# Will this change to a Trainium2 kernel pass its check?

The kernel runs 3 model parts in a row (whispd, granmoe, helium) on the 8 cores of one Trainium2 chip. It is written with Tile and Bass and kept as a source tree under src/, which a build step joins into one file. The check builds it, runs it in the instruction-level simulator with the race detector on, and compares the outputs with a reference. The source before the change passes.

## The change

~~~diff
--- a/src/common/exchange.py
+++ b/src/common/exchange.py
@@ -6,6 +6,8 @@
 class Exchange:
     def __init__(self, k, cc, dsts):
         self.k, self.cc, self.dsts = k, cc, dsts
+    def meet(self):
+        self.cc.wait_entry_barrier(synchronizes=self.dsts)
     def broadcast(self, name, src, hold=False, **pattern):
         [dst], sems = self.dsts, self.cc.sems
         inc = self.cc.remote_dma_broadcast_einops(dst, src, remote_sem=sems[ARRIVED], local_sem=sems[SENT], **pattern)
--- a/src/granmoe/loads.py
+++ b/src/granmoe/loads.py
@@ -1,4 +1,4 @@
-from src.common.stream import Gate, Load
+from src.common.stream import Gate, Load, pieces
 def loads(k, parts):
     names = {"g": "gate", "u": "up", "d": "down"}
     for part in parts.split():
@@ -6,7 +6,7 @@
             yield Gate(part[1:-1])
             continue
         src = k.ins[f"granmoe_w_{names[part[0]]}"][int(part[1]), :, :].rearrange("(k p) f -> p k f", p=128)
-        yield Load("w" + part, src)
+        yield from pieces("w" + part, src)
 def gates(k):
     yield Load("gates", k.ins["granmoe_gates"][:, :])
 
--- a/src/helium/plan.py
+++ b/src/helium/plan.py
@@ -6,15 +6,15 @@
     Buf("hwk", (128, DT, E), BF16, "g_in", "h_qkv"),
     Buf("hwv", (128, DT, E), BF16, "g_in", "h_qkv"),
     Buf("hwo", (128, DT, OUT), BF16, "g_in", "h_out"),
-    Buf("kpast", (PAST, B, E), BF16, "w_mix1", "g_mix"),
+    Buf("kpast", (PAST, B, E), BF16, "g_in", "g_mix"),
     Buf("vpast", (PAST, B, E), BF16, "g_in", "h_attn"),
     Buf("kT", (E, B, PAST), BF16, "g_mix", "h_attn"),
     Buf("trig", (2, 64), BF16, "w_in", "g_exp"),
-    Buf("trig2", (2, 128), BF16, "w_down", "w_down"),
-    Buf("trig_col", (128, 2), F32, "w_down", "w_down"),
-    Buf("swap", (128, 128), F32, "w_down", "w_down"),
-    Buf("turn", (128, 128), F32, "w_down", "h_qkv"),
-    Buf("ones_f", (128, 128), F32, "w_down", "h_attn"),
+    Buf("trig2", (2, 128), BF16, "w_sum", "w_sum"),
+    Buf("trig_col", (128, 2), F32, "w_sum", "w_sum"),
+    Buf("swap", (128, 128), F32, "w_sum", "w_sum"),
+    Buf("turn", (128, 128), F32, "w_sum", "h_qkv"),
+    Buf("ones_f", (128, 128), F32, "w_sum", "h_attn"),
     Buf("hx", (128, UNIQUE, B), BF16, "h_in", "h_out"),
     Buf("hxg", (128, DT, N), BF16, "h_in", "h_qkv"),
     Buf("hsq", (128, UNIQUE, B), BF16, "h_in", "h_in"),
--- a/src/schedule.py
+++ b/src/schedule.py
@@ -17,15 +17,13 @@
     return [*small, *plan.BUFS, *gplan.BUFS, *hplan.BUFS]
 def loads(k):
     yield from wloads.loads(k)
-    yield Gate("mix1")
-    yield from hloads.past(k, "k")
-    yield Gate("keys")
     yield from wloads.second(k)
     for group in hconfig.VECTORS:
         yield from vectors.loads(k, group)
     yield from gloads.gates(k)
     yield from hloads.trig(k)
-    yield from gloads.loads(k, "g0 u0 [mix2] d0 g1 u1 d1 [low] g2 u2 d2 g3 u3 d3")
+    yield from gloads.loads(k, "g0 u0 d0 g1 u1 d1 g2 u2 d2 g3 u3 d3")
+    yield from hloads.past(k, "k")
     yield from hloads.weights(k, "qkv")
     yield from hloads.past(k, "v")
     yield from hloads.weights(k, "o")
@@ -49,7 +47,6 @@
     for m in ("mix1", "mix2"):
         g.memset(k[m][64:, 1, :], 0.0)
     memory.twice(k)
-    enter.residual(k)
 def self_attention(k, bg):
     with opened(k, k["rx1"][:]) as x:
         late_setup(k)
@@ -59,58 +56,61 @@
         self_attn.run(k, bg)
         k.stage("w_mix1")
         x.gather("mix1", k["mix1"][:], "R p a t -> S p R a t")
-def cross_attention(k, bg):
-    keys, values = ([part(k, j) for j in range(2)] for part in (memory.key_parts, memory.value_parts))
-    with opened(k, *keys[1], *values[1], stream="pair", sends=2) as pair:
-        bg.step(4)
-        pair.to_pair(*keys, memory.ENGINES, 0)
+    enter.residual(k)
+def cross_attention(k, bg, pair, keys, values):
+    bg.step(6)
+    pair.to_pair(*keys, memory.ENGINES, 0)
+    k.vec.widen(wconfig.VECTORS[2], 6)
+    warm.run(k, 8, 6)
+    qkv.clear_queries(k, "cq")
+    k.nc.gpsimd.memset(k["pT2"][:, :, 96:], 0.0)
+    def fill():
+        bg.drain()
         pair.pair_sent("keys", keys[0], memory.ENGINES, 0)
-        k.vec.widen(wconfig.VECTORS[2], 6)
-        qkv.clear_queries(k, "cq")
-        def fill():
-            bg.drain()
-            pair.to_pair(*values, memory.ENGINES, 1)
-        k.stage("w_out1")
-        out_proj.run(k, "rx1", "woA", "woB", "xb1", "x_1", "h2", "h2T", "whispd_g_c", "whispd_b_c", fill)
+        pair.to_pair(*values, memory.ENGINES, 1)
+    k.stage("w_out1")
+    out_proj.run(k, "rx1", "woA", "woB", "xb1", "x_1", "h2", "h2T", "whispd_g_c", "whispd_b_c", fill)
     with opened(k, k["rx2"][:]) as x:
         k.stage("w_cq")
-        k.nc.gpsimd.memset(k["pT2"][:, :, 96:], 0.0)
         cross_attn.queries(k)
-        cross_attn.residual(k)
-        select.run(k)
         k.stage("w_cross")
         cross_attn.run(k)
         pair.pair_sent("values", values[0], memory.ENGINES, 1)
         k.stage("w_mix2")
         x.gather("mix2", k["mix2"][:], "R p a t -> S p R a t")
+    cross_attn.residual(k)
+    ffn.residual(k)
     warm.run(k, 14, 6)
 def feed_forward(k):
     with opened(k, k["rx3"][:]) as x:
         k.stage("w_out2")
-        out_proj.run(k, "rx2", "wcoA", "wcoB", "xb2", "x_2", "h3", "h3T", "whispd_g_m", "whispd_b_m", lambda: warm.run(k, 12, 6))
-        k.nc.scalar.preload_act_table(ACT.Gelu_apprx_tanh)
+        gelu = lambda: k.nc.scalar.preload_act_table(ACT.Gelu_apprx_tanh)
+        out_proj.run(k, "rx2", "wcoA", "wcoB", "xb2", "x_2", "h3", "h3T", "whispd_g_m", "whispd_b_m", lambda: warm.run(k, 12, 6), gelu)
         k.stage("w_up")
         ffn.up(k)
         k.nc.scalar.preload_act_table_set(norms.TABLES)
         k.stage("w_down")
-        k.vec.widen(hconfig.VECTORS[0], 0)
-        rope.make(k, 1)
         ffn.down(k)
         k.stage("w_sum")
         x.gather("low", k["part"][:LOW, :], "R p d -> S p R d")
     with opened(k, k["rx3b"][:], stream="side") as x:
         x.gather("high", k["part"][LOW:, :], "R p d -> S p R d")
-    warm.run(k, 18, 2)
+    select.run(k)
+    k.vec.widen(hconfig.VECTORS[0], 0)
+    rope.make(k, 1)
+    warm.run(k, 16, 2)
 def whispd(k):
     bg = Background(memory.units(k))
-    warm.run(k, 3, 7)
-    found = enter.stats(k)
-    k.stream.advance()
-    enter.run(k, *found)
-    bg.step(3)
-    k.vec.widen(wconfig.VECTORS[1], 4)
+    keys, values = ([part(k, j) for j in range(2)] for part in (memory.key_parts, memory.value_parts))
+    with opened(k, *keys[1], *values[1], stream="pair", sends=2) as pair:
+        warm.run(k, 3, 7)
+        found = enter.stats(k)
+        k.stream.advance()
+        enter.run(k, *found)
+        k.vec.widen(wconfig.VECTORS[1], 4)
+        pair.meet()
     self_attention(k, bg)
-    cross_attention(k, bg)
+    cross_attention(k, bg, pair, keys, values)
     feed_forward(k)
 def granmoe(k):
     with opened(k, k["rx5"][:]) as x:
--- a/src/whispd/ffn.py
+++ b/src/whispd/ffn.py
@@ -1,14 +1,16 @@
 from src.common.dt import ACT, ALU, F32
 from src.common.gemm import chain
-from src.whispd.config import HALF, KT
+from src.whispd.config import GROUPS, HALF, KT
+QUARTER = 1 / GROUPS
+def residual(k):
+    k.nc.gpsimd.tensor_scalar(k["bdown_row"][:], k["bdown_row"][:], QUARTER, None, ALU.mult)
 def up(k):
     nc = k.nc
     for m in range(KT):
         ps = k.banks.tile(m, (128, HALF), F32, "up_ps")
         chain(k, ps[:], ((k["wup"][:, c, m * 128:(m + 1) * 128], k["h3T"][:, c, :]) for c in range(KT)))
         nc.scalar.activation(k["hidT"][:, m, :], ps[:], ACT.Gelu_apprx_tanh, bias=k.vec.col("whispd_b_up", m))
-    nc.gpsimd.tensor_tensor(k["xb3"][:], k["x_2"][:], k["bdown_row"][:], ALU.add)
-    nc.gpsimd.tensor_scalar(k["xb3"][:], k["xb3"][:], 0.25, None, ALU.mult)
+    nc.vector.scalar_tensor_tensor(k["xb3"][:], k["x_2"][:], QUARTER, k["bdown_row"][:], ALU.mult, ALU.add)
 def down(k):
     for n in range(2):
         cols = slice(n * 384, (n + 1) * 384)
--- a/src/whispd/loads.py
+++ b/src/whispd/loads.py
@@ -17,13 +17,13 @@
     yield Load("x2", x[:2 * LOW, :].rearrange("(i t) d -> t i d", i=2), slice(0, LOW))
     yield Load("x2", x[2 * LOW:, :].rearrange("(i t) d -> t i d", i=2), slice(LOW, HALF))
     yield from vectors.loads(k, inward)
+    yield Load("wq", wide(w["q"]))
     yield Gate("x")
-    yield Load("mem0", mem[:, :3, :])
-    for n in "qk":
-        yield Load(f"w{n}", wide(w[n]))
+    yield Load("wk", wide(w["k"]))
     yield from vectors.loads(k, qk)
     yield Load("wv", wide(w["v"]))
     yield row(k, "v", 1)
+    yield Load("mem0", mem[:, :3, :])
     yield Load("wck", wide(w["ck"]))
     yield Load("mem1", mem[:, 3:, :])
     yield row(k, "o", HALF)
--- a/src/whispd/out_proj.py
+++ b/src/whispd/out_proj.py
@@ -5,7 +5,7 @@
 from src.common.gemm import chain
 from src.whispd.config import D, GROUPS, HALF, LN_EPS
 from src.whispd.enter import turn
-def run(k, rx, wA, wB, residual, x, h, hT, gain, bias, fill):
+def run(k, rx, wA, wB, residual, x, h, hT, gain, bias, fill, normed=lambda: None):
     mine = k[rx][:].rearrange("p (g h) a t -> p h g a t", h=2)[:, bass.ds(k.ids.pe % 2, 1), :, :, :]
     mine = mine.rearrange("p o g a t -> p (o g) a t")
     stats = k.small.tile([HALF, 2, 6], F32, name=f"st_{x}")
@@ -19,7 +19,8 @@
         chain(k, ps[:], pairs)
         k.nc.vector.tensor_tensor(k[x][:, cols], ps[:], k[residual][:, cols], ALU.add)
         norms.row_stats(k, k[x][:, cols], 1, stats, n)
+    norms.center(k, k[h][:], k[x][:], stats[:], mv[:], rstd[:], eps(k, LN_EPS, HALF))
+    normed()
     fill()
-    norms.center(k, k[h][:], k[x][:], stats[:], mv[:], rstd[:], eps(k, LN_EPS, HALF))
     turn(k, [k[h]], k[hT], gain, bias, (2, 3), HALF, "c")
 
--- a/src/whispd/plan.py
+++ b/src/whispd/plan.py
@@ -21,7 +21,7 @@
     Buf("woB", (64, 4, D), BF16, "w_in", "w_out1"),
     *[Buf(n, (HALF, D), BF16, "w_in", "w_up") for n in ("bo_row", "bco_row", "bdown_row")],
     Buf("xb1", (HALF, D), F32, "w_in", "w_out1"),
-    Buf("x_1", (HALF, D), F32, "w_out1", "w_cq"),
+    Buf("x_1", (HALF, D), F32, "w_out1", "w_mix2"),
     Buf("h2", (HALF, D), BF16, "w_out1", "w_out1"),
     Buf("h2T", (128, KT, HALF), BF16, "w_out1", "w_cq"),
     *[Buf(n, (128, KT, COLS), BF16, "w_in", {"wcq": "w_cq", "wck": "w_out1", "wcv": "w_cross"}[n]) for n in ("wcq", "wck", "wcv")],
@@ -40,7 +40,7 @@
     Buf("rx2", (128, 8, 2, HALF), BF16, "w_in", "w_out2"),
     Buf("wcoA", (128, 4, D), BF16, "w_in", "w_out2"),
     Buf("wcoB", (64, 4, D), BF16, "w_in", "w_out2"),
-    Buf("xb2", (HALF, D), F32, "w_cq", "w_out2"),
+    Buf("xb2", (HALF, D), F32, "w_mix2", "w_out2"),
     Buf("x_2", (HALF, D), F32, "w_out2", "w_up"),
     Buf("h3", (HALF, D), BF16, "w_out2", "w_out2"),
     Buf("h3T", (128, KT, HALF), BF16, "w_out2", "w_up"),
--- a/src/whispd/self_attn.py
+++ b/src/whispd/self_attn.py
@@ -27,7 +27,7 @@
     mx = k.small.tile([HALF, 3], F32, name="max1")
     for h in range(3):
         scores(k, h, mx)
-    bg.step()
+    bg.step(2)
     weights(k, 0)
     weights(k, 1)
     bg.step()
~~~

## Review

The diff adds an Exchange.meet call, moves the pair exchange open to the start of whispd, and drops Gates and moves loads in src/schedule.py. This read of src/schedule.py asks what the old order was, and which statements stand around the moved calls.

~~~text
$ cat -n src/schedule.py | sed -n '1,80p'
1	from concourse.mybir import EngineType
2	from src.common import consts, ids, norms, stream, vectors, warm
3	from src.common.background import Background
4	from src.common.dt import ACT
5	from src.common.exchange import opened
6	from src.common.stream import Gate
7	from src.granmoe import config as gconfig, enter as genter, experts, loads as gloads, plan as gplan, result as gresult, select
8	from src.helium import attn, config as hconfig, enter as henter, loads as hloads, out, past, plan as hplan, qkv as hqkv, rope
9	from src.whispd import config as wconfig, cross_attn, enter, ffn, loads as wloads, masks, memory, out_proj, plan, qkv, result, self_attn
10	from src.whispd.config import LOW
11	STAGES = ["w_in", "w_qkv", "w_self", "w_mix1", "w_out1", "w_cq", "w_cross", "w_mix2", "w_out2", "w_up", "w_down", "w_sum",
12	          "g_in", "g_exp", "g_mix", "h_in", "h_qkv", "h_attn", "h_mix", "h_out", "end"]
13	GROUPS = [*wconfig.VECTORS, *hconfig.VECTORS]
14	SHARDS = {**wconfig.SHARDS, **gconfig.SHARDS, **hconfig.SHARDS}
15	def bufs():
16	    small = [*consts.bufs("w_in", "end"), *ids.bufs("w_in", "end"), *vectors.bufs(GROUPS, "w_in", "h_in")]
17	    return [*small, *plan.BUFS, *gplan.BUFS, *hplan.BUFS]
18	def loads(k):
19	    yield from wloads.loads(k)
20	    yield Gate("mix1")
21	    yield from hloads.past(k, "k")
22	    yield Gate("keys")
23	    yield from wloads.second(k)
24	    for group in hconfig.VECTORS:
25	        yield from vectors.loads(k, group)
26	    yield from gloads.gates(k)
27	    yield from hloads.trig(k)
28	    yield from gloads.loads(k, "g0 u0 [mix2] d0 g1 u1 d1 [low] g2 u2 d2 g3 u3 d3")
29	    yield from hloads.weights(k, "qkv")
30	    yield from hloads.past(k, "v")
31	    yield from hloads.weights(k, "o")
32	def setup(k):
33	    k.ids = ids.Ids(k.nc)
34	    k.vec = vectors.Vectors(k, GROUPS)
35	    k.stream = stream.Stream(k, loads(k))
36	    k.stage("w_in")
37	    k.nc.scalar.preload_act_table_set(norms.TABLES)
38	    consts.make(k)
39	    ids.load(k)
40	    k.vec.widen(wconfig.VECTORS[0])
41	def late_setup(k):
42	    g = k.nc.gpsimd
43	    masks.run(k)
44	    qkv.clear_queries(k, "q")
45	    g.memset(k["kB"][64:, :], 0.0)
46	    qkv.set_ones(k, k["v1"])
47	    g.memset(k["pT1"][:, :, 96:], 0.0)
48	    qkv.set_ones(k, k["cv0"])
49	    for m in ("mix1", "mix2"):
50	        g.memset(k[m][64:, 1, :], 0.0)
51	    memory.twice(k)
52	    enter.residual(k)
53	def self_attention(k, bg):
54	    with opened(k, k["rx1"][:]) as x:
55	        late_setup(k)
56	        k.stage("w_qkv")
57	        qkv.run(k)
58	        k.stage("w_self")
59	        self_attn.run(k, bg)
60	        k.stage("w_mix1")
61	        x.gather("mix1", k["mix1"][:], "R p a t -> S p R a t")
62	def cross_attention(k, bg):
63	    keys, values = ([part(k, j) for j in range(2)] for part in (memory.key_parts, memory.value_parts))
64	    with opened(k, *keys[1], *values[1], stream="pair", sends=2) as pair:
65	        bg.step(4)
66	        pair.to_pair(*keys, memory.ENGINES, 0)
67	        pair.pair_sent("keys", keys[0], memory.ENGINES, 0)
68	        k.vec.widen(wconfig.VECTORS[2], 6)
69	        qkv.clear_queries(k, "cq")
70	        def fill():
71	            bg.drain()
72	            pair.to_pair(*values, memory.ENGINES, 1)
73	        k.stage("w_out1")
74	        out_proj.run(k, "rx1", "woA", "woB", "xb1", "x_1", "h2", "h2T", "whispd_g_c", "whispd_b_c", fill)
75	    with opened(k, k["rx2"][:]) as x:
76	        k.stage("w_cq")
77	        k.nc.gpsimd.memset(k["pT2"][:, :, 96:], 0.0)
78	        cross_attn.queries(k)
79	        cross_attn.residual(k)
80	        select.run(k)
~~~

The old order is shown: memory.twice runs in late_setup (line 51), and the pair exchange was opened only in cross_attention (line 64) with bg.step(4). How opened works is not in these lines. This read of src/common/exchange.py asks how opened and pair_sent order the sends and semaphores.

~~~text
$ cat -n src/common/exchange.py | sed -n '1,75p'
1	from contextlib import contextmanager
2	from concourse import bass, mybir
3	from concourse.replica_groups import get_hbm_peer
4	from src.common.dt import GROUP
5	ARRIVED, SENT = range(2)
6	class Exchange:
7	    def __init__(self, k, cc, dsts):
8	        self.k, self.cc, self.dsts = k, cc, dsts
9	    def broadcast(self, name, src, hold=False, **pattern):
10	        [dst], sems = self.dsts, self.cc.sems
11	        inc = self.cc.remote_dma_broadcast_einops(dst, src, remote_sem=sems[ARRIVED], local_sem=sems[SENT], **pattern)
12	        own = self.k.nc.gpsimd.remote_dma_broadcast_local_sem_inc
13	        self.k.marks[name] = self.cc.wait_inc(sems[SENT], own, acquire_for_writing=[src], block_collective=True)
14	        self.cc.wait_inc(sems[ARRIVED], inc, acquire=[dst], block_collective=hold)
15	    def gather(self, name, src, pattern, hold=False):
16	        self.broadcast(name, src, hold, repeat=pattern)
17	    def scatter(self, name, src, pattern, hold=False):
18	        self.broadcast(name, src, hold, rearrange=pattern)
19	    def to_pair(self, srcs, dsts, engines, turn):
20	        sems = self.cc.sems[2 * turn:2 * turn + 2]
21	        for arm in self.k.tc.SwitchCoreId([mybir.EngineType.Pool], n=128):
22	            peer = get_hbm_peer(arm.pa)
23	            self.cc.remote_dma_fused([
24	                bass.RemoteDMATransfer(
25	                    dma_engine_mask=mask & peer.peer_dma_mask,
26	                    srcs=[src],
27	                    dsts=[bass.Dst(dst, rid=peer.peer_routing_id, pnc=peer.peer_pid, write_sem=sems[ARRIVED].sem)],
28	                )
29	                for dst, src, mask in zip(dsts, srcs, engines, strict=True)
30	            ], local_sem=sems[SENT])
31	        self.cc.wait_inc(sems[ARRIVED], sum(e.bit_count() for e in engines), acquire=dsts)
32	    def pair_sent(self, name, srcs, engines, turn):
33	        n = sum(e.bit_count() for e in engines)
34	        self.k.marks[name] = self.cc.wait_inc(self.cc.sems[2 * turn + SENT], n, acquire_for_writing=srcs, block_collective=True)
35	@contextmanager
36	def opened(k, *dsts, stream=None, sends=1):
37	    with k.tc.collective(replica_groups=GROUP, shared_outs=list(dsts), sems=2 * sends, stream=stream) as cc:
38	        yield Exchange(k, cc, list(dsts))
~~~

The schedule names memory.key_parts and memory.value_parts (line 63) and memory.twice (line 51), and the diff shows memory.units in whispd. This read of src/whispd/memory.py asks how many background units exist, what each reads and writes, and which units complete the keys before to_pair.

~~~text
$ cat -n src/whispd/memory.py | sed -n '1,65p'
1	from src.common import transpose
2	from src.common.dt import ACT, BF16, F32
3	from src.common.gemm import chain
4	from src.whispd.config import COLS, E, KT
5	from src.whispd.qkv import make_values
6	TILES = 6
7	RING = (4, 5, 6, 7)
8	def turn(k, i, bank):
9	    t = k.banks.tile(bank, (128, KT, 128), BF16, "memT_ps")
10	    transpose.blocks(k, t, k[f"mem{i // 3}"][:, i % 3, :], range(KT), 128)
11	    out = k["memT"][:, :, i * 128:(i + 1) * 128]
12	    (k.nc.scalar.copy if i < 4 else k.nc.vector.tensor_copy)(out, t[:])
13	def keys(k, n, part, bank):
14	    cols = slice(n * 384, (n + 1) * 384)
15	    ps = k.banks.tile(bank, (128, 384), F32, "ck_ps")
16	    if part == 0:
17	        chain(k, ps[:], ((k["wck"][:, c, 0:128], k["memT"][:, c, cols]) for c in range(KT)))
18	        k.nc.scalar.activation(k["ckA0"][:, cols], ps[:], ACT.Identity, bias=k.vec.col("whispd_b_ck"))
19	    else:
20	        chain(k, ps[:], ((k["wck2"][:, c, :], k["memT"][:, c, cols]) for c in range(KT)))
21	        k.nc.scalar.activation(k["ckB0"][:, cols], ps[:], ACT.Identity, bias=k["bck2"][:])
22	def twice(k):
23	    for j in range(2):
24	        k.nc.gpsimd.tensor_copy(k["wck2"][:, :, 64 * j:64 * j + 64], k["wck"][:, :, 128:COLS])
25	    k.nc.gpsimd.tensor_copy(k["bck2"][0:64, :], k.vec.col("whispd_b_ck", 1, 64))
26	    k.nc.gpsimd.tensor_copy(k["bck2"][64:128, :], k.vec.col("whispd_b_ck", 1, 64))
27	def values(k, i, bank):
28	    ps = k.banks.tile(bank, (128, COLS), F32, "cv_ps")
29	    make_values(k, ps[:], [k["memT"][:, c, i * 128:(i + 1) * 128] for c in range(KT)], k["wcv"], k["bcv_row"])
30	    k.nc.scalar.copy(k["cv0"][:, i, :, :E], ps[:].rearrange("p (h e) -> p h e", e=E))
31	def units(k):
32	    ring = 0
33	    for n in range(2):
34	        for i in range(3 * n, 3 * n + 3):
35	            turn(k, i, RING[ring % 4])
36	            ring += 1
37	            yield
38	        for part in range(2):
39	            keys(k, n, part, RING[ring % 4])
40	            ring += 1
41	            yield
42	    for i in range(TILES):
43	        values(k, i, RING[ring % 4])
44	        ring += 1
45	        yield
46	ENGINES = (0x00FF, 0xFF00)
47	def key_parts(k, j):
48	    return [k[f"ck{n}{j}"][:] for n in "AB"]
49	def value_parts(k, j):
50	    return [k[f"cv{j}"][:, s, :, :] for s in (slice(0, 3), slice(3, 6))]
~~~

exchange.py shows collectives opened through tc.collective with two semaphores per send; memory.units yields 16 units (2 times 5, plus 6), and the keys need the first 10, in banks 4 to 7. This read, from the self_attn hunk, asks how many steps run there and in which banks its tiles lie.

~~~text
$ cat -n src/whispd/self_attn.py | sed -n '1,50p'
1	from src.common import softmax, warm
2	from src.common.dt import F32
3	from src.whispd.config import HALF, SCALE
4	from src.whispd.mix import divide, turn
5	from src.whispd.qkv import V
6	def keys(k, h):
7	    return k["kB" if h == 2 else "kA"]
8	def scores(k, h, mx):
9	    ps = k.banks.tile(h, (HALF, 2 * HALF), F32, "s1_ps")
10	    k.nc.tensor.matmul(ps[:], k["ident"][:HALF, :HALF], k["mask"][:].rearrange("p i t -> p (i t)"), start=True, stop=False)
11	    k.nc.tensor.matmul(ps[:], k[f"q{h}"][:], keys(k, h)[:], start=False, stop=True)
12	    softmax.row_max(k, mx[:, h:h + 1], ps[:])
13	    softmax.neg_diag(k, k["diag1"][:, h, :], mx[:, h:h + 1], HALF)
14	def weights(k, h):
15	    st = k.banks.tile(h, (HALF, 2, HALF), F32, "st1_ps")
16	    k.nc.tensor.matmul(st[:], k["ident"][:HALF, :HALF], k["maskT"][:], start=True, stop=False)
17	    softmax.shift(k, st[:], k["diag1"][:, h:h + 1, :].to_broadcast([HALF, 2, HALF]), HALF, start=False)
18	    for i in range(2):
19	        k.nc.tensor.matmul(st[:, i, :], keys(k, h)[:, i * HALF:(i + 1) * HALF], k[f"q{h}"][:], start=False, stop=i == 1)
20	    softmax.exp(k, k["pT1"][:, 2 * h:2 * h + 2, :HALF], st[:], SCALE)
21	def mix(k, h, bank):
22	    pv = k.banks.tile(bank, (128, V), F32, "pv1_ps")
23	    for i in range(2):
24	        k.nc.tensor.matmul(pv[:], k["pT1"][:, 2 * h + i, :], k["v1"][:, i, h, :], start=i == 0, stop=i == 1)
25	    divide(k, k["mixn1"], pv, h)
26	def run(k, bg):
27	    mx = k.small.tile([HALF, 3], F32, name="max1")
28	    for h in range(3):
29	        scores(k, h, mx)
30	    bg.step()
31	    weights(k, 0)
32	    weights(k, 1)
33	    bg.step()
34	    mix(k, 0, 3)
35	    weights(k, 2)
36	    mix(k, 1, 0)
37	    bg.step()
38	    mix(k, 2, 1)
39	    warm.run(k, 2, 4)
40	    turn(k, k["mix1"], k["mixn1"], (3, 2))
~~~

self_attn.run has three bg.step calls, so the old sum was 3+3+4=10 and the new is 2+1+1+6=10, matching the ten key units of memory.units before to_pair; the key count is closed. Gate, Load and pieces come from src/common/stream.py: how do gates release loads, and what do the loads wait for?

~~~text
$ cat -n src/common/stream.py | sed -n '1,75p'
1	from typing import NamedTuple
2	from src.common import order
3	RING = 24
4	class Load(NamedTuple):
5	    buf: str
6	    src: object
7	    part: object = slice(None)
8	def pieces(buf, src, width=256):
9	    for at in range(0, src.shape[2], width):
10	        cols = slice(at, at + width)
11	        yield Load(buf, src[:, :, cols], (slice(None), slice(None), cols))
12	class Gate(NamedTuple):
13	    mark: str
14	class Stream:
15	    def __init__(self, k, loads):
16	        self.k, self.loads, self.next, self.count = k, list(loads), 0, 0
17	        self.held = None
18	        self.sems = [k.tc.alloc_semaphore(f"load{i}") for i in range(RING)]
19	    def advance(self):
20	        k = self.k
21	        while self.next < len(self.loads):
22	            one = self.loads[self.next]
23	            if isinstance(one, Gate):
24	                if one.mark not in k.marks:
25	                    return
26	                self.held = k.marks[one.mark]
27	                self.next += 1
28	                continue
29	            if not k.arena.open(one.buf):
30	                return
31	            first = self.next
32	            while self.next < len(self.loads) and getattr(self.loads[self.next], "buf", None) == one.buf:
33	                self.next += 1
34	            self.issue(self.loads[first:self.next])
35	    def issue(self, parts):
36	        k, sem = self.k, self.sems[self.count % RING]
37	        self.count += 1
38	        tile = k[parts[0].buf]
39	        with k.tc.tile_critical(name=f"load_{parts[0].buf}", done={(sem, 16 * len(parts)): [tile[:]]}) as section:
40	            for one in parts:
41	                k.nc.sync.dma_start(out=tile[one.part], in_=one.src).then_inc(sem, 16)
42	        if self.held is not None:
43	            order.after(k, section, self.held, "loads wait for the exchange")
44	            self.held = None
~~~

The diff changes stages in src/whispd/plan.py for x_1 and xb2, and opens ckA1 and cv1 as shared outputs far earlier. This read asks from which stage ckA1, ckB1, cv1, xb3, wck2 and bdown_row live, and until when.

~~~text
$ cat -n src/whispd/plan.py | sed -n '1,64p'
1	from src.common.arena import Buf
2	from src.common.dt import BF16, F32
3	from src.whispd.config import COLS, D, E, HALF, HEADS, KT, LOW, S
4	BUFS = [
5	    Buf("x2", (HALF, 2, D), BF16, "w_in", "w_mix1"),
6	    Buf("h1", (HALF, 2, D), BF16, "w_in", "w_qkv"),
7	    Buf("h1T", (128, KT, 2 * HALF), BF16, "w_in", "w_qkv"),
8	    *[Buf(n, (128, KT, COLS), BF16, "w_in", "w_qkv") for n in ("wq", "wk", "wv")],
9	    Buf("bv_row", (1, COLS), BF16, "w_in", "w_qkv"),
10	    *[Buf(f"q{h}", (128, HALF), BF16, "w_in", "w_self") for h in range(3)],
11	    Buf("kA", (128, 2 * HALF), BF16, "w_qkv", "w_self"),
12	    Buf("kB", (128, 2 * HALF), BF16, "w_in", "w_self"),
13	    Buf("v1", (HALF, 2, HEADS, E + 1), BF16, "w_in", "w_self"),
14	    *[Buf(n, (HALF, 2, HALF), BF16, "w_in", "w_self") for n in ("mask", "maskT")],
15	    Buf("diag1", (HALF, 3, HALF), BF16, "w_self", "w_self"),
16	    Buf("pT1", (HALF, 6, 128), BF16, "w_in", "w_self"),
17	    Buf("mixn1", (HALF, COLS), BF16, "w_self", "w_self"),
18	    Buf("mix1", (128, 2, HALF), BF16, "w_in", "w_mix1"),
19	    Buf("rx1", (128, 8, 2, HALF), BF16, "w_in", "w_out1"),
20	    Buf("woA", (128, 4, D), BF16, "w_in", "w_out1"),
21	    Buf("woB", (64, 4, D), BF16, "w_in", "w_out1"),
22	    *[Buf(n, (HALF, D), BF16, "w_in", "w_up") for n in ("bo_row", "bco_row", "bdown_row")],
23	    Buf("xb1", (HALF, D), F32, "w_in", "w_out1"),
24	    Buf("x_1", (HALF, D), F32, "w_out1", "w_cq"),
25	    Buf("h2", (HALF, D), BF16, "w_out1", "w_out1"),
26	    Buf("h2T", (128, KT, HALF), BF16, "w_out1", "w_cq"),
27	    *[Buf(n, (128, KT, COLS), BF16, "w_in", {"wcq": "w_cq", "wck": "w_out1", "wcv": "w_cross"}[n]) for n in ("wcq", "wck", "wcv")],
28	    Buf("bcv_row", (1, COLS), BF16, "w_in", "w_cross"),
29	    *[Buf(f"mem{i}", (128, 3, D), BF16, "w_in", "w_mix1") for i in range(2)],
30	    Buf("memT", (128, KT, S // 2), BF16, "w_in", "w_cross"),
31	    Buf("wck2", (128, KT, 128), BF16, "w_in", "w_out1"),
32	    Buf("bck2", (128, 1), F32, "w_in", "w_out1"),
33	    *[Buf(f"{n}{i}", (128, S // 2), BF16, "w_in", "w_cross") for n in ("ckA", "ckB") for i in range(2)],
34	    *[Buf(f"cv{i}", (128, 6, HEADS, E + 1), BF16, "w_in", "w_cross") for i in range(2)],
35	    *[Buf(f"cq{h}", (128, HALF), BF16, "w_in", "w_cross") for h in range(3)],
36	    Buf("diag2", (HALF, 3, HALF), BF16, "w_cross", "w_cross"),
37	    Buf("pT2", (128, 36, 128), BF16, "w_mix1", "w_cross"),
38	    Buf("mixn2", (HALF, COLS), BF16, "w_cross", "w_cross"),
39	    Buf("mix2", (128, 2, HALF), BF16, "w_in", "w_mix2"),
40	    Buf("rx2", (128, 8, 2, HALF), BF16, "w_in", "w_out2"),
41	    Buf("wcoA", (128, 4, D), BF16, "w_in", "w_out2"),
42	    Buf("wcoB", (64, 4, D), BF16, "w_in", "w_out2"),
43	    Buf("xb2", (HALF, D), F32, "w_cq", "w_out2"),
44	    Buf("x_2", (HALF, D), F32, "w_out2", "w_up"),
45	    Buf("h3", (HALF, D), BF16, "w_out2", "w_out2"),
46	    Buf("h3T", (128, KT, HALF), BF16, "w_out2", "w_up"),
47	    Buf("xb3", (HALF, D), F32, "w_up", "w_down"),
48	    Buf("wup", (128, KT, D), BF16, "w_in", "w_up"),
49	    Buf("wdown", (128, KT, D), BF16, "w_in", "w_down"),
50	    Buf("hidT", (128, KT, HALF), BF16, "w_up", "w_down"),
51	    Buf("part", (HALF, D), BF16, "w_in", "w_sum"),
52	    Buf("y0Tb", (128, KT, 64), BF16, "g_mix", "g_mix"),
53	    Buf("y0", (128, D), BF16, "g_mix", "g_mix"),
54	    Buf("y0b", (64, D), BF16, "g_mix", "g_mix"),
55	    Buf("rx3", (LOW, 8, D), BF16, "w_mix2", "g_in"),
56	    Buf("rx3b", (HALF - LOW, 8, D), BF16, "w_mix2", "g_mix"),
57	]
~~~

stream.py lines 21 to 44 show that a Gate orders one load section after a mark; plan.py places ckA1, ckB1 and cv1 in w_in to w_cross. In the diff the pair with block ends after meet, before the sends. Where does the library define collective and wait_entry_barrier?

~~~text
$ grep -rnE 'def (collective|wait_entry_barrier|remote_dma_fused|wait_inc|_enter_barrier|entry_barrier)|wait_entry_barrier|class .*Collective' lib/concourse
(library or docs, not printed)
~~~

The old schedule ran select.run in stage w_cq and the diff moves it to w_sum without touching the plan of granmoe. This grep over src/granmoe asks for its Buf lines with their stages and for its uses of a bank tile.

~~~text
$ grep -rnE 'Buf\(.*"(g_|w_|h_)|banks.tile\(' src/granmoe
src/granmoe/experts.py:5:    g = k.banks.tile(2 * i, (T, F), F32, "gate_ps")
src/granmoe/experts.py:6:    u = k.banks.tile(2 * i + 1, (T, F), F32, "up_ps")
src/granmoe/experts.py:16:    t = k.banks.tile(4 + i, (128, FT, T), BF16, "hidT_ps")
src/granmoe/experts.py:26:    y = [k.banks.tile(6 + n, (T, 512), F32, "y_ps") for n in range(2)]
src/granmoe/result.py:4:    ps = k.banks.tile(bank, (128, DT, 24), F32, "y5_ps")
src/granmoe/result.py:11:        ps = k.banks.tile(bank + n, (ROWS, 512), F32, "y16_ps")
src/granmoe/plan.py:6:    *[Buf(f"wg{e}", (128, DT, F), BF16, FROM[e], "g_exp") for e in range(4)],
src/granmoe/plan.py:7:    *[Buf(f"wu{e}", (128, DT, F), BF16, FROM[e], "g_exp") for e in range(4)],
src/granmoe/plan.py:8:    *[Buf(f"wd{e}", (128, FT, D), BF16, FROM[e], "g_exp") for e in range(4)],
src/granmoe/plan.py:9:    Buf("gates", (T, 4), BF16, "w_in", "g_exp"),
src/granmoe/plan.py:10:    Buf("xT", (128, UNIQUE, T), BF16, "g_in", "h_in"),
src/granmoe/plan.py:11:    Buf("xgT", (128, DT, T), BF16, "g_in", "g_exp"),
src/granmoe/plan.py:12:    Buf("sqT", (128, UNIQUE, T), BF16, "g_in", "g_exp"),
src/granmoe/plan.py:13:    Buf("rstd_g", (T, 1), F32, "g_exp", "g_exp"),
src/granmoe/plan.py:14:    Buf("weight", (T, 4), F32, "g_exp", "g_exp"),
src/granmoe/plan.py:15:    *[Buf(f"{n}{i}", (T, F), BF16, "g_exp", "g_exp") for n in ("sg", "hid") for i in range(2)],
src/granmoe/plan.py:16:    *[Buf(f"ehT{i}", (128, FT, T), BF16, "g_exp", "g_exp") for i in range(2)],
src/granmoe/plan.py:17:    Buf("yb", (T, D), BF16, "g_exp", "g_mix"),
src/granmoe/plan.py:18:    Buf("y5", (128, DT, 24), BF16, "g_mix", "g_mix"),
src/granmoe/plan.py:19:    Buf("rx5", (128, 8, DT * 24), BF16, "w_sum", "h_in"),
src/granmoe/plan.py:20:    Buf("rx6", (128, D), BF16, "g_exp", "h_mix"),
src/granmoe/plan.py:21:    Buf("sel16", (T, ROWS), BF16, "w_in", "g_mix"),
src/granmoe/plan.py:22:    Buf("sum16", (128, ROWS), BF16, "w_in", "h_mix"),
src/granmoe/plan.py:23:    Buf("x16", (ROWS, 768), BF16, "g_mix", "h_mix"),
src/granmoe/plan.py:24:    Buf("y16", (ROWS, D), BF16, "g_mix", "h_mix"),
src/granmoe/plan.py:25:    Buf("rx7", (T, D), BF16, "g_exp", "end"),
src/granmoe/enter.py:11:        ps = k.banks.tile(banks[j], (128, 3, 2, LOW), F32, "xT_ps")
src/granmoe/enter.py:25:    ss = k.banks.tile(bank, (T, 1), F32, "ss_ps")
src/granmoe/enter.py:33:        ps = k.banks.tile(bank, (ROWS, 384), F32, "x16_ps")
~~~

The earlier grep of lib/concourse pointed to lib/concourse/tile.py, with collective at line 2266 and wait_entry_barrier at 1200; sel16 and sum16 live from w_in, past the moved select.run. This read asks how long the semaphores of a collective last after its with block, whether calls may follow, and how nested collectives are treated.

~~~text
$ cat -n lib/concourse/tile.py | sed -n '2266,2345p'
(library or docs, not printed)
~~~

The same grep pointed to lines 1141 to 1214 of lib/concourse/tile.py for remote_dma_fused and wait_entry_barrier. This read asks what a send does when the barrier was already waited.

~~~text
$ cat -n lib/concourse/tile.py | sed -n '1141,1218p'
(library or docs, not printed)
~~~

tile.py lines 2284 to 2318 refuse nested collectives, but the diff opens none nested, since pair closes after meet; line 2315 deallocates it before both sends. The sends of lines 1191 to 1198 assert nothing about being closed. This read asks what allocation and deallocation do to slots and destinations.

~~~text
$ cat -n lib/concourse/tile.py | sed -n '2345,2424p'
(library or docs, not printed)
~~~

A comment at tile.py line 2414 lets the last sends and waits of a body come after its block, but not after the next ready signal. By lines 2337 and 2422 a collective takes the next slots of a ring, and its ready signal waits for arrivals already announced on those slots and on the slots of the previous collective for its key, except those which that collective settled. Pair now takes 4 slots before rx1 takes 2 and before any pair send. How many slots does the kernel configure, and which marks feed the remaining gates?

~~~text
$ grep -rnE 'TileContext|slots|collective_sem|opened\(|Gate\(|marks|take_collective|sems=|bg\.|FROM =' src
src/schedule.py:20:    yield Gate("mix1")
src/schedule.py:22:    yield Gate("keys")
src/schedule.py:54:    with opened(k, k["rx1"][:]) as x:
src/schedule.py:64:    with opened(k, *keys[1], *values[1], stream="pair", sends=2) as pair:
src/schedule.py:65:        bg.step(4)
src/schedule.py:71:            bg.drain()
src/schedule.py:75:    with opened(k, k["rx2"][:]) as x:
src/schedule.py:88:    with opened(k, k["rx3"][:]) as x:
src/schedule.py:101:    with opened(k, k["rx3b"][:], stream="side") as x:
src/schedule.py:110:    bg.step(3)
src/schedule.py:116:    with opened(k, k["rx5"][:]) as x:
src/schedule.py:124:    with opened(k, k["rx6"][:], stream="side") as x:
src/schedule.py:133:    with opened(k, k["rx7"][:], stream="side") as x:
src/schedule.py:141:    with opened(k, k["rx8"][:]) as x:
src/schedule.py:149:    with opened(k, k["rx9"][:]) as x:
src/common/ctx.py:8:        self.marks = {}
src/common/stream.py:12:class Gate(NamedTuple):
src/common/stream.py:24:                if one.mark not in k.marks:
src/common/stream.py:26:                self.held = k.marks[one.mark]
src/common/exchange.py:13:        self.k.marks[name] = self.cc.wait_inc(sems[SENT], own, acquire_for_writing=[src], block_collective=True)
src/common/exchange.py:34:        self.k.marks[name] = self.cc.wait_inc(self.cc.sems[2 * turn + SENT], n, acquire_for_writing=srcs, block_collective=True)
src/common/exchange.py:36:def opened(k, *dsts, stream=None, sends=1):
src/common/exchange.py:37:    with k.tc.collective(replica_groups=GROUP, shared_outs=list(dsts), sems=2 * sends, stream=stream) as cc:
src/whispd/cross_attn.py:27:                k.marks.setdefault("keys", mm)
src/whispd/enter.py:24:        k.marks.setdefault("x", norms.row_stats(k, x[:, i, :], 2, st))
src/whispd/self_attn.py:30:    bg.step()
src/whispd/self_attn.py:33:    bg.step()
src/whispd/self_attn.py:37:    bg.step()
src/whispd/loads.py:20:    yield Gate("x")
src/granmoe/plan.py:4:FROM = ("w_in", "w_mix1", "w_mix2", "w_up")
src/granmoe/enter.py:14:                k.marks.setdefault("low", sums(k, ps[:, i, h, :], k["rx3"], 3 * j + i, h, LOW))
src/granmoe/loads.py:6:            yield Gate(part[1:-1])
~~~

The grep shows no slot count in src, so the ring size was not shown and slot reuse stays open. Remaining marks are also shown: Gate("x") is served by src/whispd/enter.py line 24. Arena packing and bank placement in out_proj.py were not opened either. Does the changed kernel pass the check?

## Verdict

1. The change opens the pair exchange first, moves its sends after its block, delays background units, residuals, select and rope, drops gates and splits expert loads.
2. Keys: memory.py lines 31 to 45 need ten units before the key send. Old 3+3+4=10; new 2+1+1+6=10. mem0 and mem1 live until w_mix1, where step(6) runs. Closed.
3. Early barrier: ckA1, ckB1 and cv1 live from w_in to w_cross (plan.py 33, 34). The comment at tile.py 2414 lets last sends and waits come after the block as long as they precede the next ready signal, and pair has its own stream, on which the diff opens no second collective. No nesting arises. Closed on these lines.
4. Moved readers: enter.residual reads x2, alive in w_mix1; x_1 and xb2 meet in w_mix2; sel16 and sum16 live from w_in; trig2, swap and turn move to w_sum with rope.make. Scaling bdown_row by 1/4 likely preserves the old formula, if GROUPS is 4.
5. Gates: stream.py orders one load after a mark; without it loads still wait for arena.open. Placement was not read; open, likely harmless.
6. The risk that weighs most is semaphore slots: pair takes 4, then rx1 takes 2 before the pair sends. A ring of fewer than 6 would share counts. No size was printed. Open, but likely large enough, since src sets none.
7. Weighed together, a pass is likely.

Forecast: passes.

## The check

~~~text
tile_stack_whispd_granmoe_helium.py: 47 modules, 1317 lines
Relative error of output 0 in the simulator: 4.667e-03
Relative error of output 1 in the simulator: 4.865e-03
Relative error of output 2 in the simulator: 5.770e-03
1 passed
~~~

## What the pass rests on

The check passed, with relative errors 4.667e-03, 4.865e-03 and 5.770e-03. The ten background steps before the key send look decisive, since memory.py line 21 writes ckB0 in the tenth unit. This read of src/common/background.py asks whether step counts units exactly and drain runs whatever is left.

~~~text
$ cat -n src/common/background.py | sed -n '1,30p'
1	class Background:
2	    def __init__(self, units):
3	        self.units = iter(units)
4	    def step(self, count=1):
5	        for _ in range(count):
6	            next(self.units, None)
7	    def drain(self):
8	        for _ in self.units:
9	            pass
~~~

Six of the ten steps stand in the changed src/schedule.py, the other four in self_attn.run. This read asks for the exact lines of bg.step, to_pair, the later fill and pair_sent, to see whether a unit left over would be written after the key send.

~~~text
$ cat -n src/schedule.py | sed -n '48,86p'
48	        g.memset(k[m][64:, 1, :], 0.0)
49	    memory.twice(k)
50	def self_attention(k, bg):
51	    with opened(k, k["rx1"][:]) as x:
52	        late_setup(k)
53	        k.stage("w_qkv")
54	        qkv.run(k)
55	        k.stage("w_self")
56	        self_attn.run(k, bg)
57	        k.stage("w_mix1")
58	        x.gather("mix1", k["mix1"][:], "R p a t -> S p R a t")
59	    enter.residual(k)
60	def cross_attention(k, bg, pair, keys, values):
61	    bg.step(6)
62	    pair.to_pair(*keys, memory.ENGINES, 0)
63	    k.vec.widen(wconfig.VECTORS[2], 6)
64	    warm.run(k, 8, 6)
65	    qkv.clear_queries(k, "cq")
66	    k.nc.gpsimd.memset(k["pT2"][:, :, 96:], 0.0)
67	    def fill():
68	        bg.drain()
69	        pair.pair_sent("keys", keys[0], memory.ENGINES, 0)
70	        pair.to_pair(*values, memory.ENGINES, 1)
71	    k.stage("w_out1")
72	    out_proj.run(k, "rx1", "woA", "woB", "xb1", "x_1", "h2", "h2T", "whispd_g_c", "whispd_b_c", fill)
73	    with opened(k, k["rx2"][:]) as x:
74	        k.stage("w_cq")
75	        cross_attn.queries(k)
76	        k.stage("w_cross")
77	        cross_attn.run(k)
78	        pair.pair_sent("values", values[0], memory.ENGINES, 1)
79	        k.stage("w_mix2")
80	        x.gather("mix2", k["mix2"][:], "R p a t -> S p R a t")
81	    cross_attn.residual(k)
82	    ffn.residual(k)
83	    warm.run(k, 14, 6)
84	def feed_forward(k):
85	    with opened(k, k["rx3"][:]) as x:
86	        k.stage("w_out2")
~~~

background.py lines 4 to 9 show that step consumes exactly one unit per count and drain runs the rest; schedule.py line 61 takes six, line 62 sends and line 68 drains later. With one step fewer, the tenth unit is issued behind the key send. Does the check then report unwritten bytes of ckB0?

The step count before to_pair guards that both key tensors are whole when sent. The ten key units come from 2+1+1 steps in self_attn.run and 6 in cross_attention. With 5, the tenth unit, keys with n=1 and part=1, which writes columns 384 to 767 of ckB0 (memory.py line 21), is issued only by bg.drain in fill, behind the send. The send should then read unwritten bytes of ckB0, and the late write also stands before pair_sent, which hands the source back for writing.

~~~diff
--- a/src/schedule.py
+++ b/src/schedule.py
@@ -58,7 +58,7 @@
         x.gather("mix1", k["mix1"][:], "R p a t -> S p R a t")
     enter.residual(k)
 def cross_attention(k, bg, pair, keys, values):
-    bg.step(6)
+    bg.step(5)
     pair.to_pair(*keys, memory.ENGINES, 0)
     k.vec.widen(wconfig.VECTORS[2], 6)
     warm.run(k, 8, 6)
~~~

Bad read: the simulator likely stops at the key send, or at its first use on the peer, with a report of uninitialized bytes in ckB0 or ckB1. A data race on ckB0 is the likely second outcome.

~~~text
tile_stack_whispd_granmoe_helium.py: 47 modules, 1317 lines
E   concourse.bass_interp.WorkerFailure: Worker process crashed during simulation: 2 (exit code 1), 3 (exit code 1), 8 (exit code 1)
E   Worker 2 raised RuntimeError: Attempt to read data for sbuf tensor ckB0_145 (id: 16) accessed memory that's partially uninitialized [len(self.mem_ids) = 180]
E   caused by RuntimeError: in instruction I-607: OpDebugInfo(OpDebugInfoData { op_name: None, tensorizer_id: None, filename: Some("tile_stack_whispd_granmoe_helium.py"), lineno: Some(122), bass_funcname: Some("common_exchange__Exchange.to_pair"), kernel_name: Some("test_tile_stack_whispd_granmoe_helium:timed_kernel"), 
E   (The other workers' errors are in this exception's `raised`, and on stderr.)
1 failed
~~~

## Why

The changed kernel passed, and one count it rests on is in src/schedule.py. memory.units in src/whispd/memory.py issues its key work in its first ten units; the changed steps, 2+1+1 in self_attn.run and 6 in cross_attention, issue all ten ahead of the to_pair call for the keys. With bg.step(5), the tenth unit, which writes columns 384 to 767 of ckB0, was left to bg.drain behind that call, and worker 2 stopped in Exchange.to_pair on a partly uninitialized ckB0. That run isolates the count; no run isolates the early entry barrier, the dropped gates or a possible reuse of semaphore slots. In these runs, the key send held with all ten key units issued ahead of it, as the old 3+3+4 steps also do, and failed with nine.

Read before the verdict: src/schedule.py:1-80, src/common/exchange.py:1-75, src/whispd/memory.py:1-65, src/whispd/self_attn.py:1-50, src/common/stream.py:1-75, src/whispd/plan.py:1-64, lib/concourse/tile.py:2266-2345, lib/concourse/tile.py:1141-1218, lib/concourse/tile.py:2345-2424.
